# Will this change to a Trainium2 kernel pass its check?

The kernel runs 3 model parts in a row (fnetl, yuan, dsdec) on the 8 cores of one Trainium2 chip. It is written with Tile and Bass and kept as a source tree under src/, which a build step joins into one file. The check builds it, runs it in the instruction-level simulator with the race detector on, and compares the outputs with a reference. The source before the change passes.

## The change

~~~diff
--- a/src/dsdec/plan.py
+++ b/src/dsdec/plan.py
@@ -8,7 +8,7 @@
 def bufs():
     def b(name, shape, dtype, born, dies, landing=False, on=""):
         return Buf("d." + name, shape, dtype, STEP[born], STEP[dies], landing, on)
-    late = ("att", "sum"), ("o", "mlp"), ("o", "query")
+    late = ("mlp", "mlp"), ("mlp", "query"), ("mlp", "query")
     cache = []
     for i, (load, turn) in enumerate(late):
         cache += [
@@ -19,10 +19,10 @@
         ]
     return cache + [
         b("wq", (P, 16, HEADS * 192), BF16, "att", "query"),
-        b("wkv", (P, 16, KV), BF16, "sum", "query"),
-        b("uk", (P, CC, HEADS * P), BF16, "att", "sum"),
-        b("ukT", (P, HEADS, LAT), BF16, "sum", "query"),
-        b("uv", (P, CC, HEADS * P), BF16, "sum", "mix"),
+        b("wkv", (P, 16, KV), BF16, "att", "query"),
+        b("uk", (P, CC, HEADS * P), BF16, "att", "mlp"),
+        b("ukT", (P, HEADS, LAT), BF16, "mlp", "query"),
+        b("uv", (P, CC, HEADS * P), BF16, "mlp", "mix"),
         b("turner", (P, P), BF16, "norm1", "query"),
         b("wo", (P, HEADS, 2048), BF16, "mix", "mix"),
         b("wgu", (P, 16, 2, 2 * HALF), BF16, "attend", "end"),
@@ -77,11 +77,10 @@
         return lambda t, ins: pieces(t[:], tiles(ins["dsdec_" + name][:, :]))
     load("uk", heads("w_uk"), "att")
     load("wq", whole("w_q"), "att")
-    cache(0, "att")
-    cache(1, "o")
-    load("wkv", whole("w_kv"), "sum")
-    load("uv", heads("w_uv"), "sum")
-    cache(2, "o")
+    load("wkv", whole("w_kv"), "att")
+    for b in range(SEQS):
+        cache(b, "mlp")
+    load("uv", heads("w_uv"), "mlp")
     load("wgu", lambda t, ins: gate_up_parts(t, ins["dsdec_w_gate"], ins["dsdec_w_up"]), "attend")
     load("wo", whole("w_o"), "mix")
     for u in range(2):
--- a/src/schedule.py
+++ b/src/schedule.py
@@ -3,7 +3,7 @@
 from src.common import exchange, order, setup, vectors
 from src.common.kit import Kit
 from src.common.steps import STEP
-from src.common.types import ACT
+from src.common.types import ACT, BF16
 from src.dsdec import attend as dsdec_attend
 from src.dsdec import cache, finish, newtoken, query
 from src.dsdec import plan as dsdec_plan
@@ -72,7 +72,6 @@
     attend.last_scores(k, 0)
     scored = attend.bulk_scores(k, (4, 5))
     attend.last_mix(k, (1, 2))
-    k.stream.pump(STEP["att"])
     order.run(attend.bulk_softmax(k, scored))
     k.nc.scalar.preload_act_table(ACT.Silu)
     k.warm(1.5)
@@ -81,27 +80,28 @@
     order.run(bulk_o.project(k, FILL))
     norm2.added(k, "even", parts)
     norm2.normed(k, "even")
-    k.stream.pump(STEP["o"])
     k.warm(2)
     bulk_o.attended(k, (4, 5, 6))
-    k.stream.pump(STEP["sum"])
-    k.stream.pump(STEP["mlp"])
+    k.stream.gate(k.sb["y.x2T"][:1, 0, :16].bitcast(BF16))
+    k.stream.pump(STEP["att"])
     k.warm(2)
     thin_path.gate_up(k, (0, 1))
+    k.stream.gate(k.sb["y.s"][64:65, :32])
+    k.stream.pump(STEP["mlp"])
     k.warm(1)
     thin_path.down(k, (2, 3))
-    order.run(cache.turn_up_keys(k, FILL))
-    order.run(cache.turn_cache(k, 0, FILL))
-    thin_path.finish(k, (0, 1))
+    order.run(cache.turn_up_keys(k, (0, 1)))
     k.filler.add("norms", bulk_mlp.token_norms(k, (4, 5)))
     k.filler.add("gate_up", bulk_mlp.gate_up(k, FILL))
-    k.filler.fill(3)
+    k.filler.fill(6)
+    thin_path.finish(k, (0, 1))
+    k.filler.fill(6)
 def dsdec(k):
     query.run(k, (0, 1, 2, 3))
     for par in ("odd", "even"):
         norm2.store(k, par)
-    order.run(cache.turn_cache(k, 1, FILL))
-    order.run(cache.turn_cache(k, 2, FILL))
+    for b in range(3):
+        order.run(cache.turn_cache(k, b, (0, 1, 2, 3)))
     norm2.output(k)
     k.filler.finish("gate_up")
     k.stream.pump(STEP["attend"])
~~~

## Review

The diff moves stream pumps, adds two calls of k.stream.gate and changes births and deaths of d. buffers in src/dsdec/plan.py. This look reads src/schedule.py up to line 80: what order do the pumps have before the change?

~~~text
$ cat -n src/schedule.py | sed -n '1,80p'
1	import itertools
2	from concourse import bass
3	from src.common import exchange, order, setup, vectors
4	from src.common.kit import Kit
5	from src.common.steps import STEP
6	from src.common.types import ACT
7	from src.dsdec import attend as dsdec_attend
8	from src.dsdec import cache, finish, newtoken, query
9	from src.dsdec import plan as dsdec_plan
10	from src.fnetl import dft, handover, mlp, norm1, norm2
11	from src.fnetl import plan as fnetl_plan
12	from src.yuan import attend, bulk_mlp, bulk_o, prepare, qkv, thin_path
13	from src.yuan import plan as yuan_plan
14	FILL = (4, 5, 6, 7)
15	def run(tc, ins, outs):
16	    bufs = setup.bufs() + vectors.bufs() + fnetl_plan.bufs() + yuan_plan.bufs() + dsdec_plan.bufs()
17	    loads = fnetl_plan.loads() + yuan_plan.loads() + dsdec_plan.loads()
18	    with tc.sbuf_pool(name="arena", bufs=1) as sbuf, tc.psum_pool(name="banks", bufs=1) as psum:
19	        k = Kit(tc, ins, outs, sbuf, psum, bufs, loads)
20	        k.bass, k.filler = bass, order.Filler()
21	        k.out_landings = norm2.landings(k.nc)
22	        landings = k.sb.landings() + [t[:, :, :] for t in k.out_landings.values()]
23	        dft.pads(k)
24	        k.stream.pump(STEP["start"], window=99)
25	        with exchange.opened(tc, landings) as k.ex, tc.manual_schedule():
26	            begin(k)
27	            fnet(k)
28	            yuan(k)
29	            dsdec(k)
30	def begin(k):
31	    setup.run(k)
32	    k.warm(3)
33	    dft.tables(k)
34	    dft.own_rows(k)
35	    vectors.load(k)
36	    vectors.load_own(k)
37	    dft.positions(k)
38	def fnet(k):
39	    norm1.run(k, dft.features(k))
40	    vectors.columns(k)
41	    norm1.fold(k, 2)
42	    vectors.run(k)
43	    norm1.residual(k)
44	    prepare.masks(k)
45	    prepare.swap(k)
46	    cache.pads(k)
47	    cache.rotation(k)
48	    order.run(mlp.up(k, "odd", (0, 1, 2, 3)))
49	    k.stream.gate(k.sb["f.hT.odd"][:1, 0, :32])
50	    k.stream.pump(STEP["norm1"])
51	    order.run(mlp.down(k, "odd", (0, 1, 2, 3)))
52	    order.run(mlp.up(k, "even", FILL))
53	    fold = prepare.fold(k)
54	    order.run(itertools.islice(fold, prepare.ON_DVE))
55	    norm2.added(k, "odd", norm2.sums(k, "odd", (0, 1)))
56	    norm2.normed(k, "odd")
57	    k.filler.add("down.even", mlp.down(k, "even", FILL, send=False))
58	    k.filler.fill(3.5)
59	    handover.send(k, (2, 3))
60	    order.run(fold)
61	    handover.send_residual(k, 0)
62	    k.filler.finish("down.even")
63	    prepare.tables(k, 1)
64	    k.warm(1.5)
65	def yuan(k):
66	    qkv.begin(k)
67	    for j in range(3):
68	        mlp.scatter(k, "even", j)
69	    qkv.run(k)
70	    k.stream.gate(k.sb["y.plain"][:1, 0, :32])
71	    k.stream.pump(STEP["qkv"])
72	    attend.last_scores(k, 0)
73	    scored = attend.bulk_scores(k, (4, 5))
74	    attend.last_mix(k, (1, 2))
75	    k.stream.pump(STEP["att"])
76	    order.run(attend.bulk_softmax(k, scored))
77	    k.nc.scalar.preload_act_table(ACT.Silu)
78	    k.warm(1.5)
79	    order.run(attend.bulk_mix(k, scored, (6, 7, 4, 5)))
80	    parts = norm2.sums(k, "even", (2, 3))
~~~

The order up to line 80 was shown: the pump of att stands at line 75, ahead of bulk_softmax; the later part was not shown. This look continues src/schedule.py: where do the later pumps, the turns and thin_path.finish stand?

~~~text
$ cat -n src/schedule.py | sed -n '80,135p'
80	    parts = norm2.sums(k, "even", (2, 3))
81	    order.run(bulk_o.project(k, FILL))
82	    norm2.added(k, "even", parts)
83	    norm2.normed(k, "even")
84	    k.stream.pump(STEP["o"])
85	    k.warm(2)
86	    bulk_o.attended(k, (4, 5, 6))
87	    k.stream.pump(STEP["sum"])
88	    k.stream.pump(STEP["mlp"])
89	    k.warm(2)
90	    thin_path.gate_up(k, (0, 1))
91	    k.warm(1)
92	    thin_path.down(k, (2, 3))
93	    order.run(cache.turn_up_keys(k, FILL))
94	    order.run(cache.turn_cache(k, 0, FILL))
95	    thin_path.finish(k, (0, 1))
96	    k.filler.add("norms", bulk_mlp.token_norms(k, (4, 5)))
97	    k.filler.add("gate_up", bulk_mlp.gate_up(k, FILL))
98	    k.filler.fill(3)
99	def dsdec(k):
100	    query.run(k, (0, 1, 2, 3))
101	    for par in ("odd", "even"):
102	        norm2.store(k, par)
103	    order.run(cache.turn_cache(k, 1, FILL))
104	    order.run(cache.turn_cache(k, 2, FILL))
105	    norm2.output(k)
106	    k.filler.finish("gate_up")
107	    k.stream.pump(STEP["attend"])
108	    newtoken.run(k, 3)
109	    dsdec_attend.queries(k, 0)
110	    scored = dsdec_attend.scores(k, 1)
111	    k.filler.add("down", bulk_mlp.down(k, FILL))
112	    k.filler.fill(1.5)
113	    total = dsdec_attend.soften(k, *scored)
114	    dsdec_attend.flip(k, (0, 3))
115	    dsdec_attend.mix(k, total, 1)
116	    k.stream.pump(STEP["mix"])
117	    k.filler.fill(3.5)
118	    finish.mixed(k, (0, 2, 3))
119	    finish.project(k, 1)
120	    k.filler.fill(5)
121	    finish.attended(k, (0, 2))
122	    k.filler.finish("down")
123	    finish.gate_up(k, (0, 1))
124	    k.warm(1)
125	    finish.down(k, (2, 3))
126	    order.run(bulk_mlp.output(k, (4, 5, 6, 7)))
127	    finish.output(k, (0, 1))
~~~

The diff calls cache.turn_cache and cache.turn_up_keys with other banks. This look reads src/dsdec/cache.py: which tiles, banks and engines do these functions use, and in which order do they yield?

~~~text
$ cat -n src/dsdec/cache.py | sed -n '1,75p'
1	from src.common.types import ALU, AXIS_X, P
2	from src.dsdec.config import CC, FIRST, HEADS, LAT, PAD, ROT, SEQS, SI
3	def turn_cache(k, b, banks):
4	    nc, lat, rot = k.nc, k.sb[f"d.lat{b}"], k.sb[f"d.rot{b}"]
5	    for c in range(CC):
6	        ps = k.ps.flip(banks)
7	        for i in range(SI):
8	            nc.tensor.transpose(ps[:, i * P : (i + 1) * P], lat[:, i, c * P : (c + 1) * P], k.ident[:])
9	        k.evac(k.sb[f"d.latT{b}"][:, c, :], ps[:, :])
10	        yield 0.6
11	    ps = k.ps.flip(banks)
12	    for i in range(SI):
13	        nc.tensor.transpose(ps[:ROT, i * P : (i + 1) * P], rot[:, i, :], k.ident[:])
14	    k.evac(k.sb[f"d.rotT{b}"][:, :], ps[:ROT, :])
15	    yield 0.6
16	def turn_up_keys(k, banks):
17	    for h in range(HEADS):
18	        ps = k.ps.flip(banks, cols=LAT)
19	        for c in range(CC):
20	            k.nc.tensor.transpose(ps[:, c * P : (c + 1) * P], k.sb["d.uk"][:, c, h * P : (h + 1) * P], k.ident[:])
21	        k.evac(k.sb["d.ukT"][:, h, :], ps[:, :])
22	        yield 0.3
23	def rotation(k):
24	    nc, turner = k.nc, k.sb["d.turner"]
25	    cos, sin = k.cols["dsdec_cos"], k.cols["dsdec_sin"]
26	    nc.vector.tensor_scalar_mul(turner[:], k.ident[:], cos)
27	    new = turner[:].rearrange("p (h two f) -> p h two f", h=HEADS, two=2)
28	    one = k.ident[:].rearrange("p (h two f) -> p h two f", h=HEADS, two=2)
29	    for to in range(2):
30	        nc.vector.scalar_tensor_tensor(new[:, :, to, :], one[:, :, 1 - to, :], sin, new[:, :, to, :], op0=ALU.mult, op1=ALU.add)
31	def pads(k):
32	    nc = k.nc
33	    nc.gpsimd.memset(k.sb["d.qT5"][:], 0.0)
34	    nc.gpsimd.memset(k.sb["d.mixT"][:, :, :FIRST], 0.0)
35	    own = k.sb["d.own"]
36	    rows = SEQS * PAD
37	    nc.vector.tensor_reduce(
38	        out=own[:], in_=k.ident[:rows, :rows].rearrange("p (b h) -> p b h", h=PAD), axis=AXIS_X, op=ALU.add
39	    )
~~~

Each turn takes ps from k.ps.flip(banks) and evacuates it; the pumps of o, sum and mlp stand at lines 84, 87 and 88. Hazard candidates: address reuse in the arena, the gate's reads, banks shared with a suspended gate_up. From bulk_mlp.gate_up in the diff: does it hold banks across yields?

~~~text
$ cat -n src/yuan/bulk_mlp.py | sed -n '1,60p'
1	from src.common import norms
2	from src.common.thin_mlp import blocks
3	from src.common.types import ACT, ALU, CORES, P
4	from src.yuan.bulk_o import own_sum
5	from src.yuan.config import BULK, EPS, HALF, TILES
6	PARTS = [(u, b, at, n) for u in range(2) for b, (at, n) in enumerate(blocks(HALF))]
7	NORM_TILES = [(at, min(P, BULK - at)) for at in range(0, BULK, P)]
8	def token_norms(k, banks):
9	    nc, r2, ss, tok, diag = k.nc, k.sb["y.r2"], k.sb["y.ss"], k.sb["y.tok"], k.sb["y.diag"]
10	    ps = k.ps.take(banks[0], cols=8)
11	    for i, (at, n) in enumerate(NORM_TILES):
12	        nc.tensor.matmul(ps[:n, i : i + 1], ss[:, at : at + n], k.sb["mean_of"][:, :1], start=True, stop=True)
13	    for i, (at, n) in enumerate(NORM_TILES):
14	        norms.rsqrt(k, tok[:n, i : i + 1], ps[:n, i : i + 1], EPS)
15	        nc.vector.tensor_scalar_mul(diag[:n, i, :n], k.ident[:n, :n], tok[:n, i : i + 1])
16	    yield 0.2
17	    ps = k.ps.take(banks[1], cols=BULK)
18	    for i, (at, n) in enumerate(NORM_TILES):
19	        nc.tensor.matmul(ps[:, at : at + n], k.sb["ones"][:n, :], diag[:n, i, :n], start=True, stop=True)
20	    nc.vector.tensor_copy(r2[:], ps[:, :])
21	    yield 0.8
22	def gate_up(k, banks):
23	    nc, x, r2, gs, hb = (k.nc, *(k.sb["y." + s] for s in ("xall", "r2", "gs", "hb")))
24	    for i, (u, b, at, n) in enumerate(PARTS):
25	        w, both, col = k.sb["y.wgu"], [], u * HALF + at
26	        for which in range(2):
27	            ps = k.ps.next(banks, cols=BULK)
28	            for kt in range(16):
29	                nc.tensor.matmul(ps[:n, :], w[:, kt, which, col : col + n], x[:, kt // 2, kt % 2, :BULK], start=kt == 0, stop=kt == 15)
30	                if kt == 7:
31	                    yield 1.1
32	            scaled = gs[:n, i % 2, which, :]
33	            nc.vector.tensor_tensor(scaled, ps[:n, :], r2[:n, :], op=ALU.mult)
34	            both.append(scaled)
35	            yield 1.1
36	        nc.scalar.activation(both[0], both[0], ACT.Silu)
37	        nc.vector.tensor_tensor(hb[:n, i, :], both[0], both[1], op=ALU.mult)
38	def down(k, banks):
39	    nc, wd, hb, part = k.nc, k.sb["y.wd"], k.sb["y.hb"], k.sb["y.partd"]
40	    for m in range(2):
41	        for owner in range(CORES):
42	            ps, at = k.ps.next(banks, cols=BULK), (2 * owner + m) * P
43	            for i, (u, b, _, n) in enumerate(PARTS):
44	                nc.tensor.matmul(ps[:, :], wd[:n, u, b, at : at + P], hb[:n, i, :], start=i == 0, stop=i == len(PARTS) - 1)
45	            k.evac(part[:, m, owner, :], ps[:, :])
46	            yield 0.9
47	        k.ex.scatter(k.sb["y.recvd"][:, m], part[:, m], "R p S t -> S p R t")
48	def output(k, banks):
49	    nc, y1T, rows, out = k.nc, k.sb["y.y1T"], k.sb["y.rows"], k.sb["y.out"]
50	    flips = [k.ps.flip((bank,), cols=256) for bank in banks[1:]]
51	    for m in range(2):
52	        ps = own_sum(k, k.sb["y.recvd"][:, m], banks[0])
53	        nc.vector.tensor_tensor(y1T[:, m, :BULK], ps[:, :], k.sb["y.x2T"][:, m, :BULK], op=ALU.add)
54	        yield 1.0
55	        for ps, (at, n) in zip(flips, TILES):
56	            nc.tensor.transpose(ps[:n, m * P : (m + 1) * P], y1T[:, m, at : at + n], k.ident[:])
57	    for tile, (ps, (at, n)) in enumerate(zip(flips, TILES)):
58	        k.evac(rows[:n, tile, :], ps[:n, :])
59	        k.ex.gather(out[:n, tile], rows[:n, tile, :], "R q d -> S q R d")
60	        nc.sync.dma_start(out=k.outs[1][at : at + n, :].rearrange("q (r d) -> q r d", r=8), in_=out[:n, tile])
~~~

The turn functions rely on k.ps.flip, and the diff adds k.stream.gate calls. This look searches src/ for the definitions of flip, gate, pump, fill and evac and for the uses of y.s, y.x2T and y.plain: in which files do they lie?

~~~text
$ grep -rnE 'def (flip|gate|pump|fill|finish|evac|place|token_norms)\b|y\.s"|y\.x2T|y\.plain"|"(s|x2T|plain)"' src
src/schedule.py:70:    k.stream.gate(k.sb["y.plain"][:1, 0, :32])
src/common/kit.py:15:    def evac(self, out, in_, scale=None):
src/common/arena.py:42:def place(bufs):
src/common/banks.py:15:    def flip(self, banks, cols=1024, rows=P):
src/common/stream.py:40:    def gate(self, result):
src/common/stream.py:42:    def pump(self, step, window=WINDOW):
src/common/order.py:7:    def fill(self, us):
src/common/order.py:15:    def finish(self, name):
src/build.py:181:    def place(name):
src/dsdec/plan.py:59:        b("s", (P, HALF), BF16, "last", "end"),
src/dsdec/attend.py:46:def flip(k, banks):
src/yuan/bulk_mlp.py:8:def token_norms(k, banks):
src/yuan/bulk_mlp.py:53:        nc.vector.tensor_tensor(y1T[:, m, :BULK], ps[:, :], k.sb["y.x2T"][:, m, :BULK], op=ALU.add)
src/yuan/thin_path.py:9:    thin_mlp.hidden(k, ps, HALF, rstd, sb["y.s"], sb["y.hid"])
src/yuan/thin_path.py:14:def finish(k, banks):
src/yuan/thin_path.py:16:    k.nc.vector.tensor_tensor(y1, thin.own_sum(k, banks[0]), k.sb["y.x2T"][:, :, BULK:], op=ALU.add)
src/yuan/plan.py:20:        b("plain", (P, 2, T), BF16, "qkv", "qkv"),
src/yuan/plan.py:41:        b("s", (P, HALF), BF16, "mlp", "mlp"),
src/yuan/plan.py:48:        b("x2T", (P, 2, T), F32, "sum", "end"),
src/yuan/qkv.py:21:    k.nc.scalar.copy(k.sb["y.plain"][:, slot, :], ps[:, :])
src/yuan/qkv.py:26:    nc.tensor.matmul(partner[:, :], k.sb["y.swap"][:], k.sb["y.plain"][:, slot, :], start=True, stop=True)
src/yuan/bulk_o.py:20:    nc, x2T, x2g, sq = k.nc, k.sb["y.x2T"], k.sb["y.x2g"], k.sb["y.sq"]
~~~

Yes: at lines 27-31 gate_up yields after kt == 7 with its accumulation open in ps. The grep shows gate and pump at src/common/stream.py lines 40 and 42. This look reads that file: on which engine and queue do gates and loads go, and what limits a pump?

~~~text
$ cat -n src/common/stream.py | sed -n '1,80p'
1	from dataclasses import dataclass
2	RING = 24
3	WINDOW = 12
4	DMA = 16
5	PIECE = 704
6	PART = 96 * 1024
7	def cut(dst, src, axis, most):
8	    n = dst.shape[axis]
9	    cuts = -(-n // most)
10	    out = []
11	    for c in range(cuts):
12	        part = (slice(None),) * axis + (slice(c * n // cuts, (c + 1) * n // cuts),)
13	        out.append((dst[part], src[part]))
14	    return out
15	def pieces(dst, src):
16	    out = []
17	    for d, s in cut(dst, src, 2, PIECE):
18	        row = d.shape[2] * 2
19	        out += cut(d, s, 1, max(1, PART // (8 * row)))
20	    return out
21	def tiles(ap):
22	    return ap.rearrange("(k p) n -> p k n", p=128)
23	def down_parts(t, w, half, u):
24	    full = w[u * half : u * half + 256, :].rearrange("(b p) n -> p b n", p=128)
25	    rest = w[u * half + 256 : (u + 1) * half, :].unsqueeze(1)
26	    return pieces(t[:, :2, :], full) + pieces(t[: half - 256, 2:3, :], rest)
27	def gate_up_parts(t, gate, up, kts=slice(0, 16)):
28	    rows = slice(kts.start * 128, kts.stop * 128)
29	    both = [(t[:, : kts.stop - kts.start, i, :], tiles(w[rows, :])) for i, w in enumerate((gate, up))]
30	    return [part for dst, src in both for part in pieces(dst, src)]
31	@dataclass
32	class Load:
33	    buf: str
34	    parts: object
35	    step: int
36	class Stream:
37	    def __init__(self, kit, loads):
38	        self.kit, self.loads, self.turn = kit, list(loads), 0
39	        self.ring = [kit.tc.alloc_semaphore(f"stream{i}") for i in range(RING)]
40	    def gate(self, result):
41	        self.kit.nc.sync.dma_start(out=self.kit.sb["gate"][:, : result.shape[1]], in_=result)
42	    def pump(self, step, window=WINDOW):
43	        kit, parts = self.kit, []
44	        while self.loads and self.loads[0].step <= step:
45	            load = self.loads.pop(0)
46	            tile = kit.sb[load.buf]
47	            parts += [(tile, dst, src) for dst, src in load.parts(tile, kit.ins)]
48	        while parts:
49	            now, parts = parts[:RING], parts[RING:]
50	            self.section(now, window)
51	    def section(self, parts, window):
52	        sync, done, sems = self.kit.nc.sync, {}, []
53	        with self.kit.tc.tile_critical(name=f"stream_{self.turn}", done=done):
54	            for tile, dst, src in parts:
55	                sems.append(self.ring[self.turn % RING])
56	                self.turn += 1
57	                if len(sems) > window:
58	                    sync.wait_ge(sems[-1 - window], DMA)
59	                sync.dma_start(out=dst, in_=src).then_inc(sems[-1], DMA)
60	                done[(sems[-1], DMA)] = [tile]
~~~

The definition of flip is at src/common/banks.py line 15. This look reads that file: how does flip pick a bank, and can it choose one in which a suspended gate_up still accumulates?

~~~text
$ cat -n src/common/banks.py | sed -n '1,30p'
1	from src.common.types import BANK, BF16, F32, P
2	class Banks:
3	    def __init__(self, pool):
4	        self.pool, self.serial, self.turns = pool, 0, {}
5	    def take(self, bank, cols=512, dtype=F32, rows=P, banks=1):
6	        assert cols * (4 if dtype == F32 else 2) <= BANK * banks
7	        self.serial += 1
8	        name = f"ps{bank}_{self.serial}"
9	        return self.pool.tile([rows, cols], dtype, name=name, tag=name, offset=bank * BANK)
10	    def ring(self, *banks):
11	        turn = self.turns[banks] = self.turns.get(banks, -1) + 1
12	        return banks[turn % len(banks)]
13	    def next(self, banks, **kw):
14	        return self.take(self.ring(*banks), **kw)
15	    def flip(self, banks, cols=1024, rows=P):
16	        return self.take(self.ring(*banks), cols=cols, dtype=BF16, rows=rows)
~~~

The grep shows place at src/common/arena.py line 42, and the diff changes births and deaths in the plan. This look reads the file: by which rule do buffers share addresses?

~~~text
$ cat -n src/common/arena.py | sed -n '1,80p'
1	import math
2	import random
3	from dataclasses import dataclass
4	from concourse import mybir
5	SBUF_BYTES = 212_800
6	ALIGN = 64
7	@dataclass
8	class Buf:
9	    name: str
10	    shape: tuple
11	    dtype: object
12	    born: int
13	    dies: int
14	    landing: bool = False
15	    on: str = ""
16	    at: int = 0
17	    offset: int = -1
18	    @property
19	    def bytes(self):
20	        n = mybir.dt.size(self.dtype)
21	        for d in self.shape[1:]:
22	            n *= d
23	        return -(-n // ALIGN) * ALIGN
24	def fit(bufs):
25	    taken, top = [0] * (max(b.dies for b in bufs) + 1), 0
26	    for b in bufs:
27	        life, n = range(b.born, b.dies + 1), b.bytes // ALIGN
28	        busy = 0
29	        for step in life:
30	            busy |= taken[step]
31	        free, have = ~busy & (1 << 2 * SBUF_BYTES // ALIGN) - 1, 1
32	        while have < n:
33	            shift = min(have, n - have)
34	            free &= free >> shift
35	            have += shift
36	        at = (free & -free).bit_length() - 1
37	        b.offset = at * ALIGN
38	        for step in life:
39	            taken[step] |= (1 << n) - 1 << at
40	        top = max(top, b.offset + b.bytes)
41	    return top
42	def place(bufs):
43	    order = sorted((b for b in bufs if not b.on), key=lambda b: (-math.sqrt(b.bytes) * (b.dies - b.born + 2), b.name))
44	    best, dice = fit(order), random.Random(1)
45	    for _ in range(12_000):
46	        if best <= SBUF_BYTES:
47	            break
48	        high = [i for i, b in enumerate(order) if b.offset + b.bytes > SBUF_BYTES]
49	        at = dice.choice(high) if high and dice.random() < 0.7 else dice.randrange(len(order))
50	        to = dice.randrange(at + 1) if dice.random() < 0.8 else dice.randrange(len(order))
51	        changed = order[:]
52	        changed.insert(to, changed.pop(at))
53	        used = fit(changed)
54	        if used <= best:
55	            best, order = used, changed
56	        else:
57	            fit(order)
58	    assert best <= SBUF_BYTES, f"the buffers do not fit: {best} bytes at best"
59	    return {b.name: b for b in bufs}
60	class Arena:
61	    def __init__(self, pool, bufs):
62	        self.pool, self.plan, self.live = pool, place(bufs), {}
63	    def open(self, name):
64	        if name not in self.live:
65	            b = self.plan[name]
66	            self.live[name] = self.view(b) if b.on else self.pool.tile(list(b.shape), b.dtype, name=name, tag=name, offset=b.offset)
67	        return self.live[name]
68	    def view(self, b):
69	        base, n = self.open(b.on), 1
70	        for d in b.shape[1:]:
71	            n *= d
72	        flat = base[: b.shape[0], b.at : b.at + n]
73	        names = [f"d{i}" for i in range(1, len(b.shape))]
74	        sizes = dict(zip(names[1:], b.shape[2:]))
75	        return flat.rearrange(f"p ({' '.join(names)}) -> p {' '.join(names)}", **sizes)
76	    __getitem__ = open
77	    def landings(self):
78	        return [self.open(b.name)[:] for b in self.plan.values() if b.landing]
~~~

In banks.py flip rings over a banks tuple without regard to suspended holders; stream.py sends gates and loads on sync; arena.py shares addresses of disjoint lives. The diff moves pumps behind bulk_o and thin_path. From the grep of y.s and y.x2T, src/yuan/plan.py: which steps bear the yuan tiles?

~~~text
$ cat -n src/yuan/plan.py | sed -n '1,80p'
1	from src.common.arena import Buf
2	from src.common.steps import STEP
3	from src.common.stream import Load, down_parts, gate_up_parts, pieces, tiles
4	from src.common.types import BF16, CORES, F32, P
5	from src.yuan.config import BULK, DK, HALF, HEADS, SLOT, T, TILES
6	BLOCKS = 3
7	def bufs():
8	    def b(name, shape, dtype, born, dies, landing=False, on=""):
9	        return Buf("y." + name, shape, dtype, STEP[born], STEP[dies], landing, on)
10	    return [
11	        b("w3", (P, 3, DK, 256), BF16, "norm1", "qkv"),
12	        b("whigh", (P, 3, DK, 256), BF16, "norm1", "over"),
13	        b("tmp", (P, 2, 2, 3, 256), F32, "down", "over"),
14	        b("gain", (P, 2, DK), F32, "down", "over"),
15	        b("cs", (P, 3, 2, P), BF16, "norm1", "over"),
16	        b("csT", (P, 2, T), F32, "over", "qkv"),
17	        b("ga", (P, 2, DK), BF16, "norm1", "over"),
18	        b("swap", (P, P), BF16, "norm1", "qkv"),
19	        b("rope", (P, 3, T), F32, "qkv", "o"),
20	        b("plain", (P, 2, T), BF16, "qkv", "qkv"),
21	        b("turned", (P, 2, 2, T), F32, "qkv", "qkv"),
22	        b("in", (P, CORES, SLOT // 2), F32, "start", "qkv", True),
23	        b("vin", (P, DK, T), BF16, "qkv", "qkv"),
24	        b("qT", (P, HEADS, T), BF16, "qkv", "o"),
25	        b("kT", (P, HEADS, T), BF16, "qkv", "o"),
26	        b("v", (P, 3, HEADS * P), BF16, "qkv", "o"),
27	        b("mask", (P, P + 64), BF16, "norm1", "o"),
28	        b("p", (P, 2, T), F32, "att", "o"),
29	        b("pn", (P, 5, T), BF16, "att", "o"),
30	        b("pT", (P, 2, 4 * P), BF16, "att", "o"),
31	        b("stat", (P, 16), F32, "att", "o"),
32	        b("mixT", (P, HEADS, T), BF16, "att", "o"),
33	        b("wo", (P, HEADS, 2048), BF16, "qkv", "o"),
34	        b("wgu", (P, 2 * DK, 2, 2 * HALF), BF16, "qkv", "query"),
35	        b("wd", (P, 2, BLOCKS, 2048), BF16, "qkv", "gate"),
36	        b("small", (P, 2), F32, "mlp", "mlp"),
37	        b("part", (P, 512), BF16, "mlp", "query"),
38	        b("xg", (P, 2, 32), BF16, "mlp", "query"),
39	        b("sqt", (P, 2, 32), BF16, "mlp", "query"),
40	        b("row", (1, 32), F32, "mlp", "query"),
41	        b("s", (P, HALF), BF16, "mlp", "mlp"),
42	        b("hid", (P, HALF), BF16, "mlp", "mlp"),
43	        b("hidT", (P, BLOCKS, 64), BF16, "mlp", "mlp"),
44	        b("resT", (P, 2, CORES, 40), BF16, "start", "sum", True),
45	        b("partb", (P, 16, T), BF16, "o", "sum"),
46	        b("partd", (P, 2, CORES, BULK), BF16, "attend", "end"),
47	        b("recvb", (P, CORES, 2, T), BF16, "start", "sum", on="land.bulk1"),
48	        b("x2T", (P, 2, T), F32, "sum", "end"),
49	        b("x2g", (P, 2, T), BF16, "sum", "mlp"),
50	        b("sq", (P, 2, T), BF16, "sum", "sum"),
51	        b("ssrow", (1, T), F32, "sum", "mlp"),
52	        b("ss", (CORES, T), F32, "start", "query", True),
53	        b("xall", (P, CORES, 2, T), BF16, "start", "query", on="land.bulk0"),
54	        b("tok", (P, 4), F32, "mlp", "query"),
55	        b("diag", (P, 3, P), F32, "mlp", "query"),
56	        b("r2", (P, BULK), F32, "mlp", "query"),
57	        b("gs", (P, 2, 2, BULK), BF16, "mlp", "query"),
58	        b("hb", (P, 2 * BLOCKS, BULK), BF16, "mlp", "gate"),
59	        b("recvd", (P, 2, CORES, BULK), BF16, "start", "end", on="land.bulk1"),
60	        b("y1T", (P, 2, T), BF16, "mlp", "end"),
61	        b("rows", (P, 3, 256), BF16, "end", "end"),
62	        b("out", (P, 3, CORES, 256), BF16, "start", "end", on="land.bulk0"),
63	    ]
64	def loads():
65	    out = []
66	    def load(buf, parts, step="norm1"):
67	        out.append(Load("y." + buf, parts, STEP[step]))
68	    def qkv(half):
69	        rows = slice(half * DK * P, (half + 1) * DK * P)
70	        return lambda t, ins: [
71	            part for i, n in enumerate(("w_q", "w_k", "w_v")) for part in pieces(t[:, i], by_eight(ins["yuan_" + n][rows, :]))
72	        ]
73	    def by_eight(ap):
74	        return ap.rearrange("(p k) n -> p k n", k=DK)
75	    def gains(t, ins):
76	        return [(t[:], ins["yuan_g_a"][:].rearrange("(half p k) -> p half k", half=2, k=DK))]
77	    def rotary(t, ins):
78	        tables = [(i, ins["yuan_" + n]) for i, n in enumerate(("cos", "sin"))]
79	        full = [(t[:, :2, i, :64], table[: 2 * P, :].rearrange("(t p) f -> p t f", p=P)) for i, table in tables]
80	        return full + [(t[: T - 2 * P, 2, i, :64], table[2 * P :, :]) for i, table in tables]
~~~

The arena relies on lives in steps, and turn_cache(k, 0) moves behind query.run. This look reads the changed file src/dsdec/plan.py: until which step does d.lat0 live, and which tiles are born at query?

~~~text
$ cat -n src/dsdec/plan.py | sed -n '6,85p'
6	BLOCKS = 3
7	ROWS = SEQS * PAD
8	def bufs():
9	    def b(name, shape, dtype, born, dies, landing=False, on=""):
10	        return Buf("d." + name, shape, dtype, STEP[born], STEP[dies], landing, on)
11	    late = ("att", "sum"), ("o", "mlp"), ("o", "query")
12	    cache = []
13	    for i, (load, turn) in enumerate(late):
14	        cache += [
15	            b(f"lat{i}", (P, SI, LAT), BF16, load, "attend"),
16	            b(f"rot{i}", (P, SI, ROT), BF16, load, turn),
17	            b(f"latT{i}", (P, CC, S), BF16, turn, "attend"),
18	            b(f"rotT{i}", (ROT, S), BF16, turn, "attend"),
19	        ]
20	    return cache + [
21	        b("wq", (P, 16, HEADS * 192), BF16, "att", "query"),
22	        b("wkv", (P, 16, KV), BF16, "sum", "query"),
23	        b("uk", (P, CC, HEADS * P), BF16, "att", "sum"),
24	        b("ukT", (P, HEADS, LAT), BF16, "sum", "query"),
25	        b("uv", (P, CC, HEADS * P), BF16, "sum", "mix"),
26	        b("turner", (P, P), BF16, "norm1", "query"),
27	        b("wo", (P, HEADS, 2048), BF16, "mix", "mix"),
28	        b("wgu", (P, 16, 2, 2 * HALF), BF16, "attend", "end"),
29	        b("wd0", (P, BLOCKS, 2048), BF16, "mix", "end"),
30	        b("wd1", (P, BLOCKS, 2048), BF16, "mix", "end"),
31	        b("gc", (SEQS, LAT), BF16, "start", "attend"),
32	        b("cs", (SEQS, 2, 32), BF16, "start", "attend"),
33	        b("xg", (P, 2, 32), BF16, "gate", "end"),
34	        b("sqt", (P, 2, 32), BF16, "gate", "end"),
35	        b("row", (1, 32), F32, "gate", "end"),
36	        b("junk", (SEQS, LAT), BF16, "attend", "attend"),
37	        b("small", (P, 16), F32, "query", "end"),
38	        b("qn", (P, P), BF16, "query", "query"),
39	        b("kvn", (P, KV), BF16, "query", "query"),
40	        b("qT", (P, 96), BF16, "query", "query"),
41	        b("qsrc", (32, HEADS, ROW), BF16, "query", "attend"),
42	        b("qrow", (SEQS * 16, ROW), BF16, "start", "attend", True),
43	        b("kvrow", (SEQS, CORES, KV), BF16, "start", "attend", True),
44	        b("newrow", (SEQS, ROW), BF16, "attend", "attend"),
45	        b("kr", (SEQS, 2, 2, 32), F32, "attend", "attend"),
46	        b("newT", (P, CC + 1, 4), BF16, "attend", "attend"),
47	        b("qT5", (P, CC + 1, SEQS, PAD), BF16, "norm1", "attend"),
48	        b("own", (ROWS, SEQS), F32, "norm1", "attend"),
49	        b("p", (ROWS, S), BF16, "attend", "attend"),
50	        b("pT", (P, SI, ROWS), BF16, "attend", "attend"),
51	        b("pown", (ROWS, 4), BF16, "attend", "attend"),
52	        b("pnT", (SEQS, ROWS), BF16, "attend", "attend"),
53	        b("crow", (ROWS, LAT), BF16, "attend", "mix"),
54	        b("drow", (SEQS * 16, LAT), BF16, "start", "mix", True),
55	        b("cT", (P, CC, SEQS * 16), BF16, "mix", "mix"),
56	        b("mixT", (P, HEADS, 32), BF16, "norm1", "mix"),
57	        b("part", (P, 512), BF16, "mix", "end"),
58	        b("x2", (P, 2, 32), F32, "gate", "end"),
59	        b("s", (P, HALF), BF16, "last", "end"),
60	        b("hid", (P, HALF), BF16, "last", "end"),
61	        b("hidT", (P, BLOCKS, 64), BF16, "last", "end"),
62	        b("y", (P, 2, 32), BF16, "last", "end"),
63	        b("rows", (32, 256), BF16, "last", "end"),
64	        b("all", (24, CORES, 256), BF16, "start", "end", True),
65	    ]
66	def loads():
67	    out = []
68	    def load(buf, parts, step):
69	        out.append(Load("d." + buf, parts, STEP[step]))
70	    def cache(b, step):
71	        for name in ("lat", "rot"):
72	            past = f"dsdec_{name}_past"
73	            load(f"{name}{b}", lambda t, ins, past=past: pieces(t[:], tiles(ins[past][b])), step)
74	    def heads(name):
75	        return lambda t, ins: pieces(t[:], ins["dsdec_" + name][:, :, :].rearrange("(k p) h e -> p k (h e)", p=P))
76	    def whole(name):
77	        return lambda t, ins: pieces(t[:], tiles(ins["dsdec_" + name][:, :]))
78	    load("uk", heads("w_uk"), "att")
79	    load("wq", whole("w_q"), "att")
80	    cache(0, "att")
81	    cache(1, "o")
82	    load("wkv", whole("w_kv"), "sum")
83	    load("uv", heads("w_uv"), "sum")
84	    cache(2, "o")
85	    load("wgu", lambda t, ins: gate_up_parts(t, ins["dsdec_w_gate"], ins["dsdec_w_up"]), "attend")
~~~

Dsdec plan lines 11-16: rot ends at the turn step, so the change ends d.rot0 at mlp though its turn follows query.run; overlap hazard. The fills may suspend gate_up with a FILL bank open. Which code takes banks?

~~~text
$ grep -rnE 'ps\.(take|flip|next)\(|^STEP|^STEPS|"attend"[^)]*$.*|def output|def store|enumerate\(.*split' src
src/common/kit.py:12:        ps = self.ps.take(bank)
src/common/steps.py:2:STEP = {name: i for i, name in enumerate(ORDER)}
src/common/vectors.py:50:    ps = k.ps.flip((0, 1))
src/common/vectors.py:67:    ps = k.ps.take(bank, cols=cols.stop - cols.start)
src/common/thin_mlp.py:6:    ps = k.ps.take(bank)
src/common/thin_mlp.py:14:    ps = k.ps.flip((bank,), cols=3 * 64)
src/common/thin_mlp.py:22:    ps = k.ps.take(bank)
src/common/thin.py:21:    ps, parts = k.ps.take(bank, cols=2 * T), k.sb["land.parts"]
src/common/thin.py:34:    ps = k.ps.take(bank, cols=T, rows=1)
src/common/thin.py:40:    ps = k.ps.take(bank, cols=2)
src/fnetl/norm1.py:19:    ps = k.ps.flip((0,))
src/fnetl/norm1.py:28:    ps = k.ps.take(bank, cols=HK)
src/fnetl/handover.py:14:    ps = k.ps.take(banks[1], cols=HALF)
src/fnetl/handover.py:19:    own, ps = slice(0, HALF), k.ps.flip((bank,))
src/fnetl/norm2.py:9:        ps = k.ps.take(bank)
src/fnetl/norm2.py:26:def store(k, par):
src/fnetl/norm2.py:28:def output(k):
src/fnetl/mlp.py:13:        ps = k.ps.next(banks)
src/fnetl/mlp.py:26:            ps = k.ps.next(banks)
src/fnetl/dft.py:16:        ps = k.ps.flip((0, 1))
src/fnetl/dft.py:24:    ps = [k.ps.take(b, cols=4 * P) for b in range(2, 6)]
src/fnetl/dft.py:35:    ps = [k.ps.take(b, rows=ROWS) for b in (6, 7)]
src/dsdec/query.py:13:    ps = k.ps.take(banks[0], cols=P)
src/dsdec/query.py:20:    flip = k.ps.flip(banks[3:], cols=96)
src/dsdec/query.py:24:        ps = k.ps.take(banks[h], rows=32)
src/dsdec/query.py:27:    ps = k.ps.take(banks[2], rows=32, cols=HEADS * ROT)
src/dsdec/newtoken.py:22:    ps = k.ps.flip((bank,), cols=4 * (CC + 1))
src/dsdec/finish.py:8:    ps = k.ps.flip(banks[:1], cols=CC * n)
src/dsdec/finish.py:13:        ps = k.ps.take(banks[1 + h], cols=24)
src/dsdec/finish.py:20:    ps = k.ps.take(bank)
src/dsdec/finish.py:39:def output(k, banks):
src/dsdec/finish.py:42:    ps = k.ps.flip(banks[1:], cols=256, rows=32)
src/dsdec/cache.py:6:        ps = k.ps.flip(banks)
src/dsdec/cache.py:11:    ps = k.ps.flip(banks)
src/dsdec/cache.py:18:        ps = k.ps.flip(banks, cols=LAT)
src/dsdec/attend.py:7:    ps = k.ps.flip((bank,), cols=(CC + 1) * n)
src/dsdec/attend.py:17:    ps = k.ps.take(bank, cols=S, banks=2)
src/dsdec/attend.py:25:    new = k.ps.take(bank + 2, cols=4)
src/dsdec/attend.py:48:    ps = k.ps.flip(banks[:1], cols=SI * ROWS)
src/dsdec/attend.py:55:    ps = k.ps.flip(banks[1:], cols=ROWS)
(60 lines in all)
~~~

The list, cut at 40 of 60 lines, shows no take in norm2.output, one take in norm2.py, and query takes by its banks; the step order was not printed and stays open. thin_path.py line 9 passes y.s to thin_mlp.hidden: does that code write row 64 of y.s, which the new gate reads?

~~~text
$ cat -n src/common/thin_mlp.py | sed -n '1,32p'
1	from src.common import thin
2	from src.common.types import ACT, ALU, GROUP, GROUPS, P
3	def blocks(half):
4	    return [(b, min(P, half - b)) for b in range(0, half, P)]
5	def gate_up(k, shared, w, half, bank):
6	    ps = k.ps.take(bank)
7	    thin.project(k, ps, shared, lambda kt: [w(kt)[:, g // 2, (g % 2) * half : (g % 2 + 1) * half] for g in range(GROUPS)])
8	    return ps
9	def hidden(k, ps, half, rstd, s, hid):
10	    low, high = slice(0, 64), slice(64, P)
11	    k.nc.scalar.activation(s[high, :half], ps[low, :half], ACT.Silu, scale=rstd[low])
12	    k.nc.vector.scalar_tensor_tensor(hid[high, :half], ps[high, :half], rstd[high], s[high, :half], op0=ALU.mult, op1=ALU.mult)
13	def turn_hidden(k, hid, hidT, half, bank):
14	    ps = k.ps.flip((bank,), cols=3 * 64)
15	    for b, (at, n) in enumerate(blocks(half)):
16	        k.nc.tensor.transpose(ps[:n, b * 64 : (b + 1) * 64], hid[64:P, at : at + n], k.ident[64:P, 64:P])
17	    full = 2 * 64
18	    k.nc.vector.tensor_copy(hidT[:, 0:2, :].rearrange("p b r -> p (b r)"), ps[:, :full])
19	    tail = blocks(half)[-1][1]
20	    k.nc.vector.tensor_copy(hidT[:tail, 2, :], ps[:tail, full:])
21	def down(k, hidT, w, half, bank):
22	    ps = k.ps.take(bank)
23	    parts = [(u, b, n) for u in range(2) for b, (_, n) in enumerate(blocks(half))]
24	    for u, b, n in parts:
25	        for g in range(GROUPS):
26	            k.nc.tensor.matmul(
27	                thin.group(ps, g)[:, :],
28	                hidT[:n, b, u * GROUP : (u + 1) * GROUP],
29	                thin.sums_columns(w(u)[:n, b, :], g),
30	                start=(u, b, n) == parts[0],
31	                stop=(u, b, n) == parts[-1],
32	            )
~~~

Yes: thin_mlp.py line 11 writes rows 64 to 127 of y.s, so the gate on row 64 reads written data. The banks of gate_up and the turns are disjoint. Still open are the address of d.rot0 against tiles born at query, the step order, the load steps of y.wgu and y.wd, and yuan thin_path's waits. Does the changed kernel pass?

## Verdict

1. The change moves the att and mlp pumps later, adds two gates, turns all caches after query.run and lengthens the fills.
2. Banks: gate_up keeps ps open across kt == 7 (bulk_mlp.py:27-31), in banks 4 to 7. The old fill(3) likely stopped it between groups; fill(6) twice may stop it within one. flip (banks.py:15-16) ignores holders, so turns in FILL could meet the open bank. The new turns use banks 0 to 3, turn_up_keys and thin_path.finish 0 and 1, query.run 0 to 3. Closed against gate_up for these calls.
3. Gates: thin_mlp.py:11 writes rows 64 to 127 of y.s before the gate; y.x2T is float32 (yuan/plan.py:48), so 16 columns become 32 BF16. Its writer in attended was not read; likely sound.
4. Memory: d.rot0 now lives mlp to mlp (dsdec/plan.py:16), yet its transposes follow query.run, so a query tile placed over it would be the weightiest risk. Offsets were not computed: open. The old d.rot1 (o to mlp) was already read after query.run and passed, which closes nothing but makes a lucky placement plausible.
5. Load steps of y.wgu and y.wd, fit of the arena, and sync order were not fully read: open, likely sound, since both are born at qkv.
6. The bank risk comes out well; the open ones are judged less likely than a pass.

Forecast: passes.

## The check

~~~text
tile_stack_fnetl_yuan_dsdec.py: 38 modules, 1629 lines
Relative error of output 0 in the simulator: 2.918e-03
Relative error of output 1 in the simulator: 5.866e-03
Relative error of output 2 in the simulator: 6.559e-03
1 passed
~~~

## What the pass rests on

The check passed, so no hazard fired, and the open ones remain unexplained by that. The bank choice of the turns looks most decisive. From the grep, fill is at src/common/order.py line 7: how does fill count time, and after which yield does the second fill(6) stop gate_up?

~~~text
$ cat -n src/common/order.py | sed -n '1,30p'
1	from collections import deque
2	class Filler:
3	    def __init__(self):
4	        self.jobs, self.done = deque(), set()
5	    def add(self, name, job):
6	        self.jobs.append((name, job))
7	    def fill(self, us):
8	        while us > 0 and self.jobs:
9	            name, job = self.jobs[0]
10	            try:
11	                us -= next(job)
12	            except StopIteration:
13	                self.done.add(name)
14	                self.jobs.popleft()
15	    def finish(self, name):
16	        while name not in self.done:
17	            self.fill(0.01)
18	def run(job):
19	    for _ in job:
20	        pass
21	def together(*jobs):
22	    jobs = list(jobs)
23	    while jobs:
24	        for job in list(jobs):
25	            if next(job, None) is None:
26	                jobs.remove(job)
~~~

After norms (0.2, 0.8), the first fill(6) gives 5 gate_up yields of 1.1, and the second gives 6: yield 11 is odd, so a group is open. The three turns in FILL, with CC + 1 flips each, would come round to its bank. How does Tile treat a tile at an offset whose older tile is still used later?

~~~text
$ grep -rnE 'offset.*overlap|overlap.*(release|tile)|waiting for tile slot|last use|after (it|the tile) (is|was) released|manual_schedule' lib/concourse
(library or docs, not printed)
~~~

The grep pointed to lib/concourse/tile_rust.pyi line 667 for manual_schedule and to tile_autobufs.py for overlap rules, and did not settle the outcome. This look reads the manual_schedule stub: what does it say of program order and of a tile whose slot is still in use?

~~~text
$ cat -n lib/concourse/tile_rust.pyi | sed -n '660,715p'
(library or docs, not printed)
~~~

The stub lines did not show how a slot still in use is treated; it stays open between a build deadlock and a bad read. Printed lines give yield 11, with the sixth group half done. If the three turns take FILL instead of banks 0 to 3, does the check refuse or fail?

The banks (0, 1, 2, 3) keep the turns away from gate_up, which order.Filler suspends after its yield 11, eight matmuls into its sixth group, in a FILL bank. flip and next share the FILL ring, so with FILL the fourth flip comes back to that bank. The new tile must wait for the release of gate_up's ps, whose remaining matmuls stand behind the turns on the tensor engine in the manual order. The kernel should therefore fail with a deadlock of tile slots at the build.

~~~diff
--- a/src/schedule.py
+++ b/src/schedule.py
@@ -101,7 +101,7 @@
     for par in ("odd", "even"):
         norm2.store(k, par)
     for b in range(3):
-        order.run(cache.turn_cache(k, b, (0, 1, 2, 3)))
+        order.run(cache.turn_cache(k, b, FILL))
     norm2.output(k)
     k.filler.finish("gate_up")
     k.stream.pump(STEP["attend"])
~~~

Likely a deadlock: Tile's scheduler should stop at the build, because a transpose of turn_cache(k, 0) waits for the slot of gate_up's sixth ps tile, whose last eight matmuls are ordered after it.

~~~text
tile_stack_fnetl_yuan_dsdec.py: 38 modules, 1629 lines
E   concourse.bass_interp.DeadlockException: Deadlock detected!
E   Tile ps7_120_1612 (needed by I-1613, InstMatmult from src/dsdec/cache.py:8) is waiting for a slot of tag 'ps7_120' (without tag= or offset=, a tile's tag is its name) of pool 'banks' (bufs=1); live tiles on the bytes of that tag's free slots: ps7_110_1473.
E   Tile d.wgu_1864 (needed by I-2477, InstRemoteWaitInc from src/common/stream.py:53) is waiting for a slot of tag 'd.wgu' (without tag= or offset=, a tile's tag is its name) of pool 'arena' (bufs=1); live tiles on the bytes of that tag's free slots: y.wgu_892.
E   If tiles on the same bytes must be live at the same time, give one of them other bytes, for example with offset= or a larger ring window.
Core 0 deadlocked waiting for tile slot ps7_120_1612 (space=PSUM, bytes=262144, tag=Some("ps7_120_banks_98")) in I-1613
Core 0 deadlocked waiting for tile slot d.wgu_1864 (space=SB, bytes=5603328, tag=Some("d.wgu_arena_95")) in I-2477
(cores stuck: [0]; every core's waits and its program are in check.log)
1 failed
~~~

## Why

In src/schedule.py the two fill(6) calls advance bulk_mlp.gate_up by 5 and then 6 yields after token_norms. By the amounts in bulk_mlp.py it stops halfway through its sixth group, with a PSUM tile open in a bank of FILL; the group's other matmuls are written at finish("gate_up"), after the turns. With the turns in banks 0 to 3 the kernel passed. With only FILL restored for them, Tile's scheduler deadlocked at the build: ps7_120, needed at src/dsdec/cache.py:8, waited for a slot while ps7_110 was live on its bytes. The runs do not isolate the new gates, the moved pumps or the altered life of d.rot0. Turns in FILL held when fill(3) left gate_up between groups; with a group open, they deadlocked in FILL and held in banks 0 to 3.

Read before the verdict: src/schedule.py:1-80, src/schedule.py:80-135, src/dsdec/cache.py:1-75, src/yuan/bulk_mlp.py:1-60, src/common/stream.py:1-80, src/common/banks.py:1-30, src/common/arena.py:1-80, src/yuan/plan.py:1-80, src/dsdec/plan.py:6-85, src/common/thin_mlp.py:1-32.
